# Will this change to a Trainium2 kernel pass its check?

The kernel runs 3 model parts in a row (gte, moonl, ernie) on the 8 cores of one Trainium2 chip. It is written with Tile and Bass and kept as a source tree under src/, which a build step joins into one file. The check builds it, runs it in the instruction-level simulator with the race detector on, and compares the outputs with a reference. The source before the change passes.

## The change

~~~diff
--- a/src/common/ffn.py
+++ b/src/common/ffn.py
@@ -2,7 +2,7 @@
 from src.common.mm import accumulate, cost
 LEAST = -44.0
 def buffers(lane, n, first, last):
-    return [(f"{lane}_ff_{x}{i}", (128, n), F32, first, last) for x, n in (("act", n), ("gate", 256)) for i in range(2)]
+    return [(f"{lane}_ff_{x}{i}", (128, n), F32, first, last) for x in ("act", "gate") for i in range(2)]
 def gelu_gate(cx, lane, gate, up, out):
     rows, n = gate.shape
     act = cx.new(f"{lane}_ff_act{cx.turn(lane + 'act', 2)}")[:rows, :n]
--- /dev/null
+++ b/src/common/gated.py
@@ -0,0 +1,55 @@
+from src.common.ctx import ACT, ALU
+from src.common.ffn import LEAST
+class Counter:
+    def __init__(self, engine, sem):
+        self.engine, self.sem, self.count = engine, sem, 0
+    def after(self, *waits):
+        for sem, value in waits:
+            self.engine.wait_ge(sem, value)
+        return self.engine
+    def did(self, instruction):
+        instruction.then_inc(self.sem, 1)
+        self.count += 1
+        return self.sem, self.count
+def gelu(pe, act, dve, m, gate, work):
+    mark = act.did(act.after((pe, 2 * m + 1)).activation(work[0], gate, ACT.Gelu_apprx_tanh))
+    return mark, mark, work[0]
+def silu(pe, act, dve, m, gate, work):
+    g, e = work
+    free = dve.did(dve.after((pe, 2 * m + 1)).tensor_scalar(g, gate, LEAST, None, ALU.max))
+    mark = act.did(act.after(free).activation(e, g, ACT.Exp, scale=-1.0))
+    mark = act.did(act.after(mark).activation(e, e, ACT.Ln, bias=1.0))
+    mark = act.did(act.after(mark).activation(e, e, ACT.Exp, scale=-1.0))
+    return free, mark, (g, e)
+def run(cx, tiles, n, wg, wu, rhs, hid, kind, works, reads):
+    nc, pipe = cx.nc, cx.pipe
+    banks = [cx.banks.get(b) for b in ("fa", "fa", "att", "att")]
+    act, dve = Counter(nc.scalar, pipe.act), Counter(nc.vector, pipe.dve)
+    done = {}
+    with cx.tc.tile_critical(name="hidden", done=done):
+        free, ready = {}, {}
+        def product(m):
+            mark, value = ready.pop(m)
+            rows = tiles[m]
+            if isinstance(value, tuple):
+                mark = dve.did(dve.after(mark).tensor_tensor(value[0], value[0], value[1], ALU.mult))
+                value = value[0]
+            up = banks[2 + m % 2][:rows, :n]
+            free["up", m] = dve.did(dve.after(mark, (pipe.pe, 2 * m + 2)).tensor_tensor(hid[:rows, m, :], value, up, ALU.mult))
+        for m, rows in enumerate(tiles):
+            for which, weights, bank in (("gate", wg, banks[m % 2]), ("up", wu, banks[2 + m % 2])):
+                if (which, m - 2) in free:
+                    nc.tensor.wait_ge(*free[which, m - 2])
+                for i, (lhsT, x) in enumerate(zip(weights(m), rhs)):
+                    step = nc.tensor.matmul(bank[:rows, :n], lhsT=lhsT, rhs=x, start=i == 0, stop=i == len(rhs) - 1)
+                step.then_inc(pipe.pe, 1)
+                if which == "gate":
+                    work = [t[:rows, :n] for t in works[m % 2]]
+                    free["gate", m], *ready_m = kind(pipe.pe, act, dve, m, banks[m % 2][:rows, :n], work)
+                    ready[m] = tuple(ready_m)
+                    if m:
+                        product(m - 1)
+        product(len(tiles) - 1)
+        used = banks + [hid] + [t for pair in works for t in pair]
+        done.update({(pipe.pe, 2 * len(tiles)): reads, (act.sem, act.count): used, (dve.sem, dve.count): used})
+
--- a/src/gte/ffn.py
+++ b/src/gte/ffn.py
@@ -1,4 +1,4 @@
-from src.common import ffn, mm, weights
+from src.common import ffn, gated, mm, weights
 from src.common.ctx import ACT
 from src.common.rsqrt import TABLES
 from src.gte.config import CHUNK, FF
@@ -10,7 +10,14 @@
     by_k = lambda w: lambda m: [w(k)[:, mm.column(m)] for k in range(6)]
     if c == 0:
         nc.scalar.preload_act_table(ACT.Gelu_apprx_tanh)
-    yield from ffn.hidden(cx, s, FF, CHUNK, by_k(wg), by_k(wu), [x[:, :, k, :] for k in range(6)], hid, ffn.gelu_gate)
+    args = by_k(wg), by_k(wu), [x[:, :, k, :] for k in range(6)]
+    if c == 0:
+        works = [[cx.new(f"a_ff_act{i}")] for i in range(2)]
+        reads = [cx.t(f"g_w{n}{i}") for n in "gu" for i in range(2)] + [cx.t("g_xga")]
+        gated.run(cx, FF, CHUNK, *args, hid, gated.gelu, works, reads)
+        yield 6 * mm.cost(CHUNK, 6), 0.8
+    else:
+        yield from ffn.hidden(cx, s, FF, CHUNK, *args, hid, ffn.gelu_gate)
     if c == 1:
         nc.scalar.preload_act_table_set(TABLES)
         cx.arena.passed.add("gelu")
--- a/src/moonl/ffn.py
+++ b/src/moonl/ffn.py
@@ -1,4 +1,4 @@
-from src.common import ffn, mm, weights
+from src.common import ffn, gated, mm, weights
 from src.moonl.config import CHUNK, FF
 def run(cx, c):
     nc, s = cx.nc, "ab"[c]
@@ -6,7 +6,14 @@
     hid, part = cx.t(f"m_hid{s}"), cx.t(f"m_part{s}")
     x = cx.t(f"m_h2g{s}")[:].rearrange("p r (k t) -> p r k t", k=8)
     by_k = lambda w: lambda m: [w(k)[:, m * 128 : m * 128 + FF[m]] for k in range(8)]
-    yield from ffn.hidden(cx, s, FF, CHUNK, by_k(wg), by_k(wu), [x[:, :, k, :] for k in range(8)], hid, ffn.silu_gate)
+    args = by_k(wg), by_k(wu), [x[:, :, k, :] for k in range(8)]
+    if c == 0:
+        works = [[cx.new(f"a_ff_{x}{i}") for x in ("gate", "act")] for i in range(2)]
+        reads = [cx.t(f"m_w{n}{i}") for n in "gu" for i in range(2)] + [cx.t("m_h2ga")]
+        gated.run(cx, FF, CHUNK, *args, hid, gated.silu, works, reads)
+        yield 6 * mm.cost(CHUNK, 8), 0.8
+    else:
+        yield from ffn.hidden(cx, s, FF, CHUNK, *args, hid, ffn.silu_gate)
     yield from ffn.down(cx, s, 8, FF, CHUNK, cx.t("m_wd0"), hid, part)
     yield 0.0, 0.5 + cx.xch.scatter(f"m_partg{s}", part[:].rearrange("p r k t -> p r (k t)"))
 
~~~

## Review

The change moves the gate and up products of the c == 0 feed-forward, in gte and in moonl, into a critical section each, with hand-kept semaphores pipe.pe, pipe.act and pipe.dve. Question: where in src/ are pipe, tile_critical and the ff buffers named, and who else uses them?

~~~text
$ grep -rnE 'pipe|tile_critical|_ff_|ffn\.buffers|buffers\(' src
src/main.py:5:from src.common.pipeline import Pipeline
src/main.py:24:    cx.arena, cx.stream, cx.pipe, cx.vec = Arena(schedule.TIMES), Stream(cx), Pipeline(cx), schedule.VECTORS
src/main.py:25:    cx.arena.add(schedule.buffers())
src/gte/plan.py:4:def buffers():
src/gte/plan.py:23:        rows += weights.buffers(f"g_w{n}", k, m, per, "boot", "gf_b")
src/gte/plan.py:45:        rows += norms.buffers(s, 8, 40, "go_a", "eu") + ffn.buffers(s, 320, "gf_a", "eu")
src/ernie/plan.py:3:def buffers():
src/ernie/plan.py:9:        rows += weights.buffers(f"e_w{n}", k, m, per, first, last)
src/moonl/plan.py:3:def buffers():
src/moonl/plan.py:14:        rows += weights.buffers(f"m_w{n}", k, m, per, "gf_a", last)
src/schedule.py:23:def buffers():
src/common/stream.py:16:        with self.cx.tc.tile_critical(name=f"load_{name}", done={(sem, 16 * len(pairs)): [self.cx.t(name)]}):
src/common/weights.py:3:def buffers(name, k, m, per, first, last):
src/common/ffn.py:4:def buffers(lane, n, first, last):
src/common/ffn.py:5:    return [(f"{lane}_ff_{x}{i}", (128, n), F32, first, last) for x, n in (("act", n), ("gate", 256)) for i in range(2)]
src/common/ffn.py:8:    act = cx.new(f"{lane}_ff_act{cx.turn(lane + 'act', 2)}")[:rows, :n]
src/common/ffn.py:16:    g, e = (cx.new(f"{lane}_ff_{x}{i}")[:rows, :n] for x in ("gate", "act"))
src/common/ffn.py:40:        cx.pipe.run("down", groups, ("fa", "fa", "att", "att"), n, put, [weights, hid], part)
src/common/rsqrt.py:5:def buffers(lane, n, first, last):
src/common/pipeline.py:4:        self.pe, self.act, self.dve = (cx.tc.alloc_semaphore(f"pipe_{n}") for n in ("pe", "act", "dve"))
src/common/pipeline.py:13:        with self.cx.tc.tile_critical(name=name, done=done):
src/common/norms.py:3:def buffers(lane, k, n, first, last):
src/common/norms.py:4:    return rsqrt_buffers(lane, n, first, last) + [
~~~

The grep shows Pipeline in src/common/pipeline.py allocating pipe_pe, pipe_act and pipe_dve, used at src/common/ffn.py line 40. Question: how does Pipeline.run count on these semaphores, and does it assume they start at zero?

~~~text
$ cat -n src/common/pipeline.py | sed -n '1,60p'
1	class Pipeline:
2	    def __init__(self, cx):
3	        self.cx = cx
4	        self.pe, self.act, self.dve = (cx.tc.alloc_semaphore(f"pipe_{n}") for n in ("pe", "act", "dve"))
5	    def run(self, name, groups, banks, columns, put, reads, out):
6	        nc, last = self.cx.nc, len(groups) - 1
7	        tiles = [self.cx.banks.get(bank) for bank in banks]
8	        copiers = ((nc.vector.tensor_copy, nc.vector, self.dve), (nc.scalar.copy, nc.scalar, self.act))
9	        turns = [m % 2 for m in range(last + 1)]
10	        done = {(self.pe, last + 1): list(reads)}
11	        for side, (_, _, sem) in enumerate(copiers):
12	            done[sem, turns.count(side)] = tiles + [out]
13	        with self.cx.tc.tile_critical(name=name, done=done):
14	            for m, pairs in enumerate(groups):
15	                ps = tiles[m % len(tiles)][:, :columns]
16	                behind = m - len(tiles)
17	                if behind >= 0:
18	                    nc.tensor.wait_ge(copiers[turns[behind]][2], turns[: behind + 1].count(turns[behind]))
19	                for i, (lhsT, rhs) in enumerate(pairs):
20	                    step = nc.tensor.matmul(ps, lhsT=lhsT, rhs=rhs, start=i == 0, stop=i == len(pairs) - 1)
21	                step.then_inc(self.pe, 1)
22	                copy, engine, sem = copiers[turns[m]]
23	                engine.wait_ge(self.pe, m + 1)
24	                copy(*put(m, ps)).then_inc(sem, 1)
~~~

In lines 10 to 24 Pipeline.run writes its waits and the values in done as counts of one run from zero, and these lines hold no reset. Question: what do hidden, gelu_gate, silu_gate and down do in the old src/common/ffn.py, and which waits ordered them?

~~~text
$ cat -n src/common/ffn.py | sed -n '1,60p'
1	from src.common.ctx import ACT, ALU, F32
2	from src.common.mm import accumulate, cost
3	LEAST = -44.0
4	def buffers(lane, n, first, last):
5	    return [(f"{lane}_ff_{x}{i}", (128, n), F32, first, last) for x, n in (("act", n), ("gate", 256)) for i in range(2)]
6	def gelu_gate(cx, lane, gate, up, out):
7	    rows, n = gate.shape
8	    act = cx.new(f"{lane}_ff_act{cx.turn(lane + 'act', 2)}")[:rows, :n]
9	    cx.nc.scalar.activation(act, gate, ACT.Gelu_apprx_tanh)
10	    yield
11	    cx.nc.vector.tensor_tensor(out, act, up(), ALU.mult)
12	def silu_gate(cx, lane, gate, up, out):
13	    nc = cx.nc
14	    rows, n = gate.shape
15	    i = cx.turn(lane + "act", 2)
16	    g, e = (cx.new(f"{lane}_ff_{x}{i}")[:rows, :n] for x in ("gate", "act"))
17	    nc.vector.tensor_scalar(g, gate, LEAST, None, ALU.max)
18	    nc.scalar.activation(e, g, ACT.Exp, scale=-1.0)
19	    nc.scalar.activation(e, e, ACT.Ln, bias=1.0)
20	    nc.scalar.activation(e, e, ACT.Exp, scale=-1.0)
21	    nc.vector.tensor_tensor(g, g, e, ALU.mult)
22	    yield
23	    nc.vector.tensor_tensor(out, g, up(), ALU.mult)
24	def hidden(cx, lane, tiles, n, wg, wu, rhs, hid, gate):
25	    for m, rows in enumerate(tiles):
26	        pg = cx.banks.get("f" + lane)
27	        accumulate(cx, pg[:rows, :n], list(zip(wg(m), rhs)))
28	        pu = []
29	        rest = gate(cx, lane, pg[:rows, :n], lambda: pu[0][:rows, :n], hid[:rows, m, :])
30	        next(rest)
31	        yield cost(n, len(rhs)), 0.0
32	        pu.append(cx.banks.get("f" + lane))
33	        accumulate(cx, pu[0][:rows, :n], list(zip(wu(m), rhs)))
34	        next(rest, None)
35	        yield cost(n, len(rhs)), 0.0 if m < len(tiles) - 1 else 0.8
36	def down(cx, lane, outs, tiles, n, weights, hid, part):
37	    put = lambda m, sums: (part[:, :, m, :], sums.rearrange("p (r t) -> p r t", r=8))
38	    groups = [[(weights[:rows, k, m * 128 : m * 128 + 128], hid[:rows, k, :]) for k, rows in enumerate(tiles)] for m in range(outs)]
39	    if lane == "a":
40	        cx.pipe.run("down", groups, ("fa", "fa", "att", "att"), n, put, [weights, hid], part)
41	        yield outs * cost(n, len(tiles)), 0.0
42	        return
43	    for m, pairs in enumerate(groups):
44	        ps = cx.banks.get("f" + lane)
45	        accumulate(cx, ps[:, :n], pairs)
46	        (cx.nc.scalar.copy if m % 2 else cx.nc.vector.tensor_copy)(*put(m, ps[:, :n]))
47	        yield cost(n, len(tiles)), 0.0
~~~

The listing shows silu_gate and gelu_gate at lines 6 to 23 leaving waits to Tile. The three semaphores are shared by the pipeline sections named down and the new sections named hidden, and both count from zero. Question: which pages in docs/ describe critical sections, and what do they say of done and of semaphores that count again from zero?

~~~text
$ grep -rnE 'tile_critical|done=' docs
(library or docs, not printed)
~~~

The grep in docs points to docs/trainium-docs/programming-models/02-tile.md lines 118 to 160, where values are said to count from the entry of a section. Question: which duties does that page leave to the body, and what must done name?

~~~text
$ cat -n docs/trainium-docs/programming-models/02-tile.md | sed -n '114,172p'
(library or docs, not printed)
~~~

02-tile.md lines 118 to 172 show that Tile adds no wait between body instructions, under done= shifts the body's waits on a listed semaphore by its count on entry, and leaves body order to the kernel. Hazards open: reuse of works, banks shared, the counts, a blocked queue. Question: where in src/ are banks defined and used?

~~~text
$ grep -rnE 'def (get|new|turn|t|add|place|passed|release)\b|class |banks|\.passed' src
src/main.py:2:from src.common.banks import Banks
src/main.py:27:    with tc.tile_pool(name="arena", bufs=1) as cx.arena.live, tc.psum_pool(name="banks", bufs=1) as psum:
src/main.py:28:        cx.banks = Banks(psum)
src/gte/front.py:7:    ps = cx.banks.get("sa")
src/gte/front.py:19:        ps = cx.banks.get(bank, BF)
src/gte/front.py:28:        ps = cx.banks.get("any", BF)
src/gte/front.py:39:    ps, row, col = cx.banks.get("sb"), cx.t("g_brow"), cx.t("g_bcol")
src/gte/front.py:47:    ps = cx.banks.get(bank)
src/gte/front.py:55:    ps = cx.banks.get("att")
src/gte/front.py:69:    ps = cx.banks.get("sa" if j % 2 else "sb")
src/gte/ffn.py:16:        cx.arena.passed.add("gelu")
src/gte/out.py:6:    ps = cx.banks.get("s" + s)
src/gte/oproj.py:8:    ps = cx.banks.get("s" + s)
src/ernie/attn.py:23:    pt = cx.banks.get("att")
src/ernie/attn.py:34:    sc, sn = cx.banks.get("pair"), cx.banks.get("sa")
src/ernie/attn.py:42:    pz, po = cx.banks.get("att"), cx.banks.get("att")
src/ernie/ffn.py:9:    pa, pb = cx.banks.get("fa"), cx.banks.get("fa")
src/ernie/ffn.py:17:    ps = cx.banks.get("sa")
src/ernie/cache.py:8:            ps = cx.banks.get("att", BF)
src/ernie/qkv.py:15:    ps = cx.banks.get("fa")
src/ernie/qkv.py:22:    pv = cx.banks.get("fa")
src/ernie/qkv.py:26:    pr = cx.banks.get("sa")
src/ernie/out.py:7:    ps = cx.banks.get("fa")
src/ernie/prep.py:8:    ps = cx.banks.get("sb")
src/ernie/oproj.py:7:    ps = cx.banks.get("sa")
src/moonl/latent.py:10:    ps = cx.banks.get("f" + s)
src/moonl/latent.py:15:    pr = cx.banks.get("f" + s)
src/moonl/qkv.py:10:        ps = cx.banks.get("f" + s)
src/moonl/qkv.py:17:    ps = cx.banks.get("f" + s)
src/moonl/qkv.py:25:    ps = cx.banks.get("f" + s)
src/moonl/out.py:6:    ps = cx.banks.get("s" + s)
src/moonl/prep.py:22:    ps = cx.banks.get("att", BF)
src/moonl/oproj.py:7:    ps = cx.banks.get("s" + s)
src/schedule.py:65:        ps = cx.banks.get("fb" if rank == 1 else "fa")
src/schedule.py:85:    cx.arena.passed |= {"boot", "g_front"}
src/common/ctx.py:9:class Ctx:
src/common/ctx.py:12:        self.arena = self.banks = self.stream = self.xch = self.pid = None
src/common/ctx.py:14:    def t(self, name):
src/common/ctx.py:18:    def new(self, name):
src/common/ctx.py:21:    def turn(self, name, n):
(74 lines in all)
~~~

The page read last leaves reuse of works in the body to the kernel's own waits. Question: what values do CHUNK and FF take in src/?

~~~text
$ grep -rnE 'CHUNK|FF\b|class (Arena|Banks|Stream)|TIMES' src
src/main.py:24:    cx.arena, cx.stream, cx.pipe, cx.vec = Arena(schedule.TIMES), Stream(cx), Pipeline(cx), schedule.VECTORS
src/gte/config.py:2:CHUNK, OWN, HEAD = 320, 40, 8
src/gte/config.py:3:FF = [128, 128, 128]
src/gte/front.py:4:from src.gte.config import CHUNK, OWN, spread
src/gte/front.py:46:    cols = slice(c * CHUNK, (c + 1) * CHUNK)
src/gte/front.py:48:    mm.accumulate(cx, ps[:, :CHUNK], [(cx.t(f"g_w{n}")[:, k, 0:128], xT[:, k, cols]) for k in range(6)])
src/gte/front.py:49:    cx.nc.scalar.activation(cx.t(f"g_{n}plain")[:, cols], ps[:, :CHUNK], ACT.Identity, bias=cx.t("g_bcol")[:, mm.column("qk".index(n), 1)])
src/gte/front.py:52:    cols = slice(c * CHUNK, (c + 1) * CHUNK)
src/gte/front.py:56:    mm.accumulate(cx, ps[:, :CHUNK], [(cx.swap32[:], plain[:, cols])])
src/gte/front.py:58:    nc.vector.tensor_tensor(b[:, cols], ps[:, :CHUNK], sin[:, cols], ALU.mult)
src/gte/front.py:64:    mine = bass.ds((cx.pid % 2) * CHUNK, CHUNK)
src/gte/attn.py:4:from src.gte.config import CHUNK, SCALE, TOKENS
src/gte/attn.py:16:        yield mm.cost(CHUNK, 2), 0.0
src/gte/attn.py:36:    yield from unit(cx, OWN, q[:, 0:CHUNK], shifts, 0, "sa", nrm, later)
src/gte/attn.py:42:    nc.vector.tensor_scalar(flat(mixa, slice(0, 128)), ps[:, :CHUNK], keep[:, 0:1], bias[:, 0:1], ALU.mult, ALU.add)
src/gte/attn.py:43:    nc.vector.tensor_scalar(flat(mixb, slice(64, 128)), ps[64:128, :CHUNK], keep[64:128, 1:2], bias[64:128, 1:2], ALU.mult, ALU.add)
src/gte/attn.py:55:    yield from unit(cx, OWN, q[:, CHUNK:TOKENS], shifts, 2, "sb", nrm)
src/gte/attn.py:57:    cx.nc.vector.tensor_scalar(mixb[0:64].rearrange("p s a -> p (s a)"), ps[0:64, :CHUNK], cx.t("g_bcol")[0:64, 2:3], None, ALU.add)
src/gte/ffn.py:4:from src.gte.config import CHUNK, FF
src/gte/ffn.py:13:    yield from ffn.hidden(cx, s, FF, CHUNK, by_k(wg), by_k(wu), [x[:, :, k, :] for k in range(6)], hid, ffn.gelu_gate)
src/gte/ffn.py:17:    yield from ffn.down(cx, s, 6, FF, CHUNK, cx.t("g_wd0"), hid, part)
src/ernie/config.py:3:FF = [128, 128, 128]
src/ernie/ffn.py:4:from src.ernie.config import FF, KT, SEQS
src/ernie/ffn.py:12:        for m in range(len(FF)):
src/ernie/ffn.py:19:        mm.accumulate(cx, ps[:, mm.column(m, SEQS)], [(wd(k)[:, mm.column(m)], hid[:, k, :]) for k in range(len(FF))])
src/moonl/config.py:2:CHUNK, OWN = 256, 32
src/moonl/config.py:3:FF = [128, 128, 96]
src/moonl/attn.py:2:from src.moonl.config import CHUNK, SCALE
src/moonl/attn.py:10:        yield mm.cost(CHUNK, 2), 0.0
src/moonl/attn.py:29:    cx.nc.vector.tensor_copy(mix[:].rearrange("p s a -> p (s a)"), ps[:, :CHUNK])
src/moonl/ffn.py:2:from src.moonl.config import CHUNK, FF
src/moonl/ffn.py:8:    by_k = lambda w: lambda m: [w(k)[:, m * 128 : m * 128 + FF[m]] for k in range(8)]
src/moonl/ffn.py:9:    yield from ffn.hidden(cx, s, FF, CHUNK, by_k(wg), by_k(wu), [x[:, :, k, :] for k in range(8)], hid, ffn.silu_gate)
src/moonl/ffn.py:10:    yield from ffn.down(cx, s, 8, FF, CHUNK, cx.t("m_wd0"), hid, part)
src/moonl/qkv.py:3:from src.moonl.config import CHUNK
src/moonl/qkv.py:8:    cols = slice(c * CHUNK, (c + 1) * CHUNK)
src/moonl/qkv.py:11:        mm.accumulate(cx, ps[:, :CHUNK], [(cx.t("m_wqr")[:, i, k, :], h[:, :, k, :]) for k in range(8)])
src/moonl/qkv.py:12:        nc.vector.tensor_tensor(cx.t(f"m_q{i}{c}")[:], ps[:, :CHUNK], cx.t(f"m_tab{i}")[:, cols], ALU.mult)
src/moonl/qkv.py:13:        yield mm.cost(CHUNK, 8), 0.0
src/moonl/qkv.py:18:    mm.accumulate(cx, ps[:, :CHUNK], [(wl[:, k, 0], low[:, :, k, :]) for k in range(2)])
(49 lines in all)
~~~

The new section takes four banks by the names fa and att before it opens. Question: which PSUM banks do the names fa and att give, in what rotation, and can two of the four be the same bank?

~~~text
$ cat -n src/common/banks.py | sed -n '1,40p'
1	from src.common.ctx import BF, F32
2	BANK = 2048
3	CLASSES = {
4	    "fa": (0, 1),
5	    "fb": (2, 3),
6	    "att": (4, 5),
7	    "sa": (6,),
8	    "sb": (7,),
9	    "pair": (0, 2),
10	    "any": (4, 5, 0, 1, 2, 3),
11	}
12	class Banks:
13	    def __init__(self, pool):
14	        self.pool, self.turn = pool, {}
15	    def get(self, cls, dtype=F32):
16	        banks = CLASSES[cls]
17	        i = self.turn[cls] = (self.turn.get(cls, -1) + 1) % len(banks)
18	        wide = cls == "pair"
19	        cols = (1024 if wide else 512) * (1 if dtype == F32 else 2)
20	        kind = "f" if dtype == F32 else "h"
21	        return self.pool.tile([128, cols], dtype, name=f"ps{banks[i]}", tag=f"{'w' if wide else 'b'}{kind}{banks[i]}", offset=banks[i] * BANK)
~~~

gte FF has three tiles, so m = 2 reuses works[0]; fa is banks 0 and 1, att 4 and 5, all distinct. Inside a body Tile adds no wait between its instructions, even within one engine, as read in 02-tile.md. Question: what do the docs say of the race detector and of same-engine order?

~~~text
$ grep -rnE 'race detector|detect_race|same engine|same-engine' docs
(library or docs, not printed)
~~~

The gelu write of works[0] at m = 2 has no wait on product(0). Question: where in lib/concourse is the detector defined?

~~~text
$ grep -rnE 'class .*Race|happens.?before|vector clock|race_detect' lib/concourse
(library or docs, not printed)
~~~

The docs grep points to 02-vector-engine.md line 325 on same-engine read after write; in silu, g of m = 2 overwrites what product(0) read, a write after read. Question: which same-engine pairs on the vector engine does that page call safe or unsafe?

~~~text
$ cat -n docs/trainium-docs/engines/02-vector-engine.md | sed -n '306,332p'
(library or docs, not printed)
~~~

02-vector-engine.md line 325 says of a read after write on one engine that the DRAIN between the two does not secure it. The grep in lib/concourse points to lib/concourse/race_detector.pyi lines 41 to 112. Question: what order does the RaceDetector there take between engines, that of waits and increments or that of simulated time?

~~~text
$ cat -n lib/concourse/race_detector.pyi | sed -n '1,78p'
(library or docs, not printed)
~~~

Line 73 of race_detector.pyi names a clock of an engine, carried by a remote DMA; the detector likely orders by waits rather than time. The gelu write of works[0] at m = 2 has no ordering against product(0). Question: does the check report that pair?

## Verdict

1. The change puts the lane-a hidden products of gte and moonl into one section each, with done. Before, Tile ordered each act tile; 02-tile.md lines 118 to 172 leave order inside a body to the kernel.
2. gte FF has three tiles, so m = 0 and m = 2 share works[0]. gelu for m = 2 runs on nc.scalar and waits for pe >= 5 (2 * 2 + 1). Gate 2 on nc.tensor waits for free["gate", 0], the gelu mark. Up 1 finds no ("up", -1). Up 2 waits for product 0, but stands behind gate 2. product(0) on nc.vector reads works[0] after act 1 and pe 2, and no wait of gelu 2 covers it. Write after read is unordered.
3. silu: g for m = 2 follows product(0) on nc.vector and its mark 5 (g0 1, g1 2, product(0) 3 and 4) precedes the Exp, so e is ordered. The g overwrite rests on vector order alone.
4. Banks: fa 0 and 1, att 4 and 5, distinct; gate and up reuse wait on free.
5. Counts: the three semaphores are listed in done, so Tile shifts the body's waits on them by their counts on entry; pe adds 2 * 3 = 6, the listed value. Queue order: no wait points forward.
6. The detector likely follows waits, so step 2 fires.

Forecast: data race.

## The check

~~~text
tile_stack_gte_moonl_ernie.py: 48 modules, 1520 lines
E   concourse.bass_interp.WorkerRaceCondition: Worker process crashed during simulation: 1 (exit code 1), 2 (exit code 1), 3 (exit code 1), 4 (exit code 1), 5 (exit code 1), 6 (exit code 1), 7 (exit code 1), 8 (exit code 1)
E   Worker 1 raised bass_rust.RaceCondition: Single-core race (core 0)
E   WRITE(a_ff_act0_1068) without proper synchronization with prior op READ(a_ff_act0_1068) which is DVE instruction #107, but this WRITE is only synchronized with DVE instructions through #89.
E   Prior Instruction I-1100 : DVE TensorTensor wait:S[pipe_pe]>=2 out=[dt.bfloat16@g_hida_1065_set:[[960, 128], [1, 320]]] in=[dt.float32@a_ff_act0_1068_set:[[320, 128], [1, 320]], dt.float32@ps5_1072_set:[[512, 128], [1, 320]]] op=AluOpType.mult  update:S[pipe_dve]++1 layer=timed_kernel
E   Current Instruction I-1115 : ACT Activation wait:S[pipe_pe]>=5 out=[dt.float32@a_ff_act0_1068_set:[[320, 128], [1, 320]]] in=[dt.float32@ps0_1070_set:[[512, 128], [1, 320]], 0, 1, 0] func=ActivationFunctionType.Gelu_apprx_tanh  update:S[pipe_act]++1 layer=timed_kernel
E   Prior READ AP: PhysicalAccessPattern(ap=[[320, 128], [1, 320]], offset=0, dtype=dt.float32, dynamic_ap_info=None, memref='a_ff_act0_1068', memsetref='a_ff_act0_1068_set', shape_register=None, bass_ap=None)
E   Current WRITE AP: PhysicalAccessPattern(ap=[[320, 128], [1, 320]], offset=0, dtype=dt.float32, dynamic_ap_info=None, memref='a_ff_act0_1068', memsetref='a_ff_act0_1068_set', shape_register=None, bass_ap=None)
E   Shadow view of prior READ:681
E   Shadow view of current WRITE:681
E   Prior Instruction Traceback:
E     File "test_sim_stack_gte_moonl_ernie.py", line 1161, in test_tile_stack_gte_moonl_ernie
E       _rtest()
E     File "test_sim_stack_gte_moonl_ernie.py", line 867, in test_tile_stack_gte_moonl_ernie
E       _ret = tile_stack_gte_moonl_ernie_kernel(tc, ins, outs)
E     File "src/main.py:35, in tile_stack_gte_moonl_ernie_kernel
E       schedule__run(cx)
E     File "src/schedule.py:88, in schedule__run
E       common_weave__weave([
E     File "src/common/weave.py:17, in common_weave__weave
E       step = next(lane, None)
E     File "src/common/weave.py:30, in common_weave__chain
E       yield from stage
E     File "src/schedule.py:50, in schedule__lane
E       yield from stage("gf_" + s, gte_ffn__run(cx, c))
E     File "src/common/ctx.py:27, in stage
E       yield from part
E     File "src/gte/ffn.py:17, in gte_ffn__run
E       common_gated__run(cx, gte_config__FF, gte_config__CHUNK, *args, hid, common_gated__gelu, works, reads)
E     File "src/common/gated.py:51, in common_gated__run
E       product(m - 1)
E     File "src/common/gated.py:38, in product
E       free["up", m] = dve.did(dve.after(mark, (pipe.pe, 2 * m + 2)).tensor_tensor(hid[:rows, m, :], value, up, common_ctx__ALU.mult))
E   Current Instruction Traceback:
E     File "test_sim_stack_gte_moonl_ernie.py", line 1161, in test_tile_stack_gte_moonl_ernie
E       _rtest()
E     File "test_sim_stack_gte_moonl_ernie.py", line 867, in test_tile_stack_gte_moonl_ernie
E       _ret = tile_stack_gte_moonl_ernie_kernel(tc, ins, outs)
E     File "src/main.py:35, in tile_stack_gte_moonl_ernie_kernel
E       schedule__run(cx)
E     File "src/schedule.py:88, in schedule__run
...
E     File "src/common/gated.py:15, in common_gated__gelu
E       mark = act.did(act.after((pe, 2 * m + 1)).activation(work[0], gate, common_ctx__ACT.Gelu_apprx_tanh))
E   caused by RuntimeError: in instruction I-1115: OpDebugInfo(OpDebugInfoData { op_name: None, tensorizer_id: None, filename: Some("tile_stack_gte_moonl_ernie.py"), lineno: Some(655), bass_funcname: Some("common_gated__gelu"), kernel_name: Some("test_tile_stack_gte_moonl_ernie:timed_kernel"), 
E   (The other workers' errors are in this exception's `raised`, and on stderr.)
1 failed
~~~

## Finding the cause

The check named the pair: gelu on ACT writes a_ff_act0 after pipe_pe >= 5 alone, while product(0) on DVE reads it. Question: at which lines of src/common/gated.py do waits on free and on work stand, so that one wait can be added?

~~~text
$ grep -rnE 'free|work|wait_ge|product' src/common/gated.py
8:            self.engine.wait_ge(sem, value)
14:def gelu(pe, act, dve, m, gate, work):
15:    mark = act.did(act.after((pe, 2 * m + 1)).activation(work[0], gate, ACT.Gelu_apprx_tanh))
16:    return mark, mark, work[0]
17:def silu(pe, act, dve, m, gate, work):
18:    g, e = work
19:    free = dve.did(dve.after((pe, 2 * m + 1)).tensor_scalar(g, gate, LEAST, None, ALU.max))
20:    mark = act.did(act.after(free).activation(e, g, ACT.Exp, scale=-1.0))
23:    return free, mark, (g, e)
24:def run(cx, tiles, n, wg, wu, rhs, hid, kind, works, reads):
30:        free, ready = {}, {}
31:        def product(m):
38:            free["up", m] = dve.did(dve.after(mark, (pipe.pe, 2 * m + 2)).tensor_tensor(hid[:rows, m, :], value, up, ALU.mult))
41:                if (which, m - 2) in free:
42:                    nc.tensor.wait_ge(*free[which, m - 2])
47:                    work = [t[:rows, :n] for t in works[m % 2]]
48:                    free["gate", m], *ready_m = kind(pipe.pe, act, dve, m, banks[m % 2][:rows, :n], work)
51:                        product(m - 1)
52:        product(len(tiles) - 1)
53:        used = banks + [hid] + [t for pair in works for t in pair]
~~~

src/common/gated.py line 15 waits for pe alone and line 42 holds nc.tensor, not the activation engine, on free. Line 38 records the mark of each product as free["up", m]. Question: does the check pass once nc.scalar waits for free["up", m - 2] before line 48?

The message names a write of a_ff_act0 by ACT I-1115, which waits only for pipe_pe >= 5, against a read by DVE I-1100, which waits for pipe_pe >= 2. These are gelu at m = 2 (src/common/gated.py line 15) and product(0) (line 38). Line 47 gives both m = 0 and m = 2 the tile works[0]. The value 5 is 2 * 2 + 1, gate 2. Gate 2 on nc.tensor waits at line 42 for free["gate", 0], which is the gelu mark of m = 0, and up 2, which waits for free["up", 0], comes after it. So no wait leads from product(0) to gelu 2. In the old gelu_gate Tile ordered the act tile itself. The new section, with line 15 waiting for the matmuls alone, lost that order.

~~~diff
--- a/src/common/gated.py
+++ b/src/common/gated.py
@@ -45,6 +45,8 @@
                 step.then_inc(pipe.pe, 1)
                 if which == "gate":
                     work = [t[:rows, :n] for t in works[m % 2]]
+                    if ("up", m - 2) in free:
+                        act.after(free["up", m - 2])
                     free["gate", m], *ready_m = kind(pipe.pe, act, dve, m, banks[m % 2][:rows, :n], work)
                     ready[m] = tuple(ready_m)
                     if m:
~~~

The report on a_ff_act0 should go away, because ACT waits for the product of m - 2 before it overwrites the tile. No cycle arises, since that product needs only work that stands earlier in the queues: gates, ups and the marks before it. The check likely passes; the same-engine overwrite of g in silu is the remaining doubt.

~~~text
tile_stack_gte_moonl_ernie.py: 48 modules, 1522 lines
E   concourse.bass_interp.WorkerRaceCondition: Worker process crashed during simulation: 1 (exit code 1), 2 (exit code 1), 3 (exit code 1), 4 (exit code 1), 5 (exit code 1), 6 (exit code 1), 7 (exit code 1), 8 (exit code 1)
E   Worker 1 raised bass_rust.RaceCondition: Single-core race (core 0)
E   WRITE(a_ff_gate0_2463) without proper synchronization with prior op READ(a_ff_gate0_2463) which is DVE instruction #222, but this WRITE is only synchronized with DVE instructions through #221.
E   Prior Instruction I-2517 : DVE TensorTensor wait:S[pipe_pe]>=14 out=[dt.bfloat16@m_hida_2461_set:[[768, 128], [1, 256]]] in=[dt.float32@a_ff_gate0_2463_set:[[320, 128], [1, 256]], dt.float32@ps5_2469_set:[[512, 128], [1, 256]]] op=AluOpType.mult  update:S[pipe_dve]++1 layer=timed_kernel
E   Current Instruction I-2537 : DVE TensorScalarPtr wait:S[pipe_pe]>=17 out=[dt.float32@a_ff_gate0_2463_set:[[320, 96], [1, 256]]] in=[dt.float32@ps0_2467_set:[[512, 96], [1, 256]], -44] op0=AluOpType.max reverse0=False op1=AluOpType.bypass reverse1=False apply_transpose=False is_tensor_scalar_addr=False is_scalar_tensor_tensor=False is_tensor_tensor_scan=False negate_second_output=False  update:S[pipe_dve]++1 layer=timed_kernel
E   Prior READ AP: PhysicalAccessPattern(ap=[[320, 128], [1, 256]], offset=0, dtype=dt.float32, dynamic_ap_info=None, memref='a_ff_gate0_2463', memsetref='a_ff_gate0_2463_set', shape_register=None, bass_ap=None)
E   Current WRITE AP: PhysicalAccessPattern(ap=[[320, 96], [1, 256]], offset=0, dtype=dt.float32, dynamic_ap_info=None, memref='a_ff_gate0_2463', memsetref='a_ff_gate0_2463_set', shape_register=None, bass_ap=None)
E   Shadow view of prior READ:1445
E   Shadow view of current WRITE:1489
E   Prior Instruction Traceback:
E     File "test_sim_stack_gte_moonl_ernie.py", line 1161, in test_tile_stack_gte_moonl_ernie
E       _rtest()
E     File "test_sim_stack_gte_moonl_ernie.py", line 867, in test_tile_stack_gte_moonl_ernie
E       _ret = tile_stack_gte_moonl_ernie_kernel(tc, ins, outs)
E     File "src/main.py:35, in tile_stack_gte_moonl_ernie_kernel
E       schedule__run(cx)
E     File "src/schedule.py:88, in schedule__run
E       common_weave__weave([
E     File "src/common/weave.py:17, in common_weave__weave
E       step = next(lane, None)
E     File "src/common/weave.py:30, in common_weave__chain
E       yield from stage
E     File "src/schedule.py:59, in schedule__lane
E       yield from stage("mf_" + s, moonl_ffn__run(cx, c))
E     File "src/common/ctx.py:27, in stage
E       yield from part
E     File "src/moonl/ffn.py:13, in moonl_ffn__run
E       common_gated__run(cx, moonl_config__FF, moonl_config__CHUNK, *args, hid, common_gated__silu, works, reads)
E     File "src/common/gated.py:53, in common_gated__run
E       product(m - 1)
E     File "src/common/gated.py:38, in product
E       free["up", m] = dve.did(dve.after(mark, (pipe.pe, 2 * m + 2)).tensor_tensor(hid[:rows, m, :], value, up, common_ctx__ALU.mult))
E   Current Instruction Traceback:
E     File "test_sim_stack_gte_moonl_ernie.py", line 1161, in test_tile_stack_gte_moonl_ernie
E       _rtest()
E     File "test_sim_stack_gte_moonl_ernie.py", line 867, in test_tile_stack_gte_moonl_ernie
E       _ret = tile_stack_gte_moonl_ernie_kernel(tc, ins, outs)
E     File "src/main.py:35, in tile_stack_gte_moonl_ernie_kernel
E       schedule__run(cx)
E     File "src/schedule.py:88, in schedule__run
...
E     File "src/common/gated.py:19, in common_gated__silu
E       free = dve.did(dve.after((pe, 2 * m + 1)).tensor_scalar(g, gate, common_ffn__LEAST, None, common_ctx__ALU.max))
E   caused by RuntimeError: in instruction I-2537: OpDebugInfo(OpDebugInfoData { op_name: None, tensorizer_id: None, filename: Some("tile_stack_gte_moonl_ernie.py"), lineno: Some(659), bass_funcname: Some("common_gated__silu"), kernel_name: Some("test_tile_stack_gte_moonl_ernie:timed_kernel"), 
E   (The other workers' errors are in this exception's `raised`, and on stderr.)
1 failed
~~~

The report on a_ff_act0 is gone; the new one names a_ff_gate0, with g of silu at m = 2 written on DVE over the read by product(0) on the same engine. Question: does the check pass once nc.vector waits for that product too?

The message names DVE I-2537, the tensor_scalar of src/common/gated.py line 19 at m = 2, which writes a_ff_gate0 after pipe_pe >= 17, against DVE I-2517, the multiplication of line 38 in product(0), which reads it after pipe_pe >= 14. The write is ordered with DVE through #221, and the read is #222. Counts at entry were 12: 12 + 5 = 17 and 12 + 2 = 14. Both use works[0], since 2 % 2 = 0. The detector did not take the read's earlier place in the queue of DVE as order here, and 02-tile.md says that Tile adds no wait within one engine in a body. The wait of the first patch stands on act alone, so g of m = 2 has none. The new line 19, whose wait names pe alone, set it off.

~~~diff
--- a/src/common/gated.py
+++ b/src/common/gated.py
@@ -47,6 +47,7 @@
                     work = [t[:rows, :n] for t in works[m % 2]]
                     if ("up", m - 2) in free:
                         act.after(free["up", m - 2])
+                        dve.after(free["up", m - 2])
                     free["gate", m], *ready_m = kind(pipe.pe, act, dve, m, banks[m % 2][:rows, :n], work)
                     ready[m] = tuple(ready_m)
                     if m:
~~~

The report on a_ff_gate0 should go away, because DVE waits for its own mark of product(m - 2), which stands earlier in its queue, so no cycle arises. The check likely passes.

~~~text
tile_stack_gte_moonl_ernie.py: 48 modules, 1523 lines
Relative error of output 0 in the simulator: 3.766e-03
Relative error of output 1 in the simulator: 6.464e-03
Relative error of output 2 in the simulator: 7.955e-03
1 passed
~~~

## Why

The work tiles are works[m % 2], so m = 2 reuses those of m = 0. In src/common/gated.py, gelu's ACT write of a_ff_act0 at m = 2 waited for pipe_pe >= 5 alone, and no wait ordered it after the DVE read in product(0); the first run raised RaceCondition on that pair. With an ACT wait for free["up", m - 2], the next run named a_ff_gate0 in silu; with the same wait on DVE added, the check passed.

The first try slipped by putting the wait on ACT alone: DVE overwrites a_ff_gate0, and the detector did not accept DVE's queue order after product(0)'s read.

In these runs, overwriting a work tile at m = 2 failed on the matmul count alone, and held where Tile ordered it or the overwriting engine had waited for product(0)'s mark.

Read before the verdict: src/common/pipeline.py:1-60, src/common/ffn.py:1-60, docs/trainium-docs/programming-models/02-tile.md:114-172, src/common/banks.py:1-40, docs/trainium-docs/engines/02-vector-engine.md:306-332, lib/concourse/race_detector.pyi:1-78.
